# Will this change to a Trainium2 kernel pass its check?

The kernel runs 3 model parts in a row (gpt2xl, stablelm, starcoder3) on the 8 cores of one Trainium2 chip. It is written with Tile and Bass and kept as a source tree under src/, which a build step joins into one file. The check builds it, runs it in the instruction-level simulator with the race detector on, and compares the outputs with a reference. The source before the change passes.

## The change

~~~diff
--- a/src/chain.py
+++ b/src/chain.py
@@ -11,30 +11,36 @@
 FIRST, SECOND = CHUNKS
 def run(p):
     k, s, small, heads, att = p.k, p.scoped, p.small, p.heads, p.att
-    hT, vec = p.norm1.hT, p.small.first
-    own_h = p.shared.columns(FIRST, hT[0])
+    h, vec = p.norm1.columns, p.small.first
+    own_h = p.shared.columns(FIRST, p.norm1.hT)
     yield Lock(True)
-    swap = p.swap[0].exchange(side=False, more=p.shared.moves()).open()
-    p.prepare_first()
-    yield from s("qkv0", qkv.project_qk(k, FIRST, att, hT[0], heads, vec))
-    yield from s("qkv0", qkv.project_v(k, FIRST, att.v, hT[0], heads, small.value_bias))
+    p.shared.exchange.open()
+    p.shared.masks.build()
+    yield from s("qkv0", qkv.project_qk(k, FIRST, att, h, heads, vec))
+    maxima = attend.Maxima(k, heads)
+    for tile in FIRST.tiles:
+        yield from s("max0", maxima.scores(tile))
+    yield from s("qkv0", qkv.project_v(k, FIRST, att.v, h, heads, small.value_bias))
     yield from s("own0", p.shared.project(FIRST, own_h, att.shared, vec))
     yield from s("own1", p.shared.project(SECOND, p.norm1.own, att.shared, vec))
+    p.shared.exchange.send()
     yield Urgent(True)
-    yield from s("max0", attend.Maxima(k, heads).run(FIRST.tiles))
+    swap = p.swap[0].exchange().open()
+    p.pad_swaps()
+    for _ in FIRST.tiles:
+        yield from s("max0", maxima.turn())
     yield from s("mix0", attend.Mix(k, FIRST, heads, p.swap[0].sources()).run())
     p.wait_swap0 = swap.send()
     yield Lock(False)
     k.stream.issue(*p.wo.loads()[2:], after=p.wait_swap0)
+    yield Mark("swap0")
+    yield from s("own0", p.shared.attend(FIRST, p.swap[0].shared[HD:PARTS, :]))
     yield Urgent(False)
-    yield Mark("swap0")
-    yield from pause(EXCHANGE)
-    yield from s("own0", p.shared.attend(FIRST, p.swap[0].shared[HD:PARTS, :]))
+    yield from pause(0.4 * EXCHANGE)
     yield Urgent(True)
     yield from s("proj0", project(k, FIRST, p.wo, p.swap[0], p.own[0]))
     yield Mark("proj0")
-    p.small.flip()
-    p.small.rows3.rotation()
+    p.small.groups.flip()
     yield from urgent(s("ln2_0", p.norm2[0].run(p.own[0].x1, small.groups)))
     p.mlp = [mlp.Mlp(k, c, p.w, n, p.small.later) for c, n in zip(CHUNKS, p.norm2)]
     yield Mark("norm0")
--- a/src/common/exchange.py
+++ b/src/common/exchange.py
@@ -15,13 +15,13 @@
 def scatter(out, src, pattern, **sizes):
     return Move("rearrange", out, src, pattern, **sizes)
 class Exchange:
-    def __init__(self, k, moves, side=False, behind=()):
-        self.k, self.side, self.groups = k, side, [list(g) for g in (moves, behind) if g]
+    def __init__(self, k, moves, stream=None, behind=()):
+        self.k, self.stream, self.groups = k, stream, [list(g) for g in (moves, behind) if g]
     def add(self, behind):
         self.groups.append(list(behind))
     def open(self):
         outs = [m.out for g in self.groups for m in g]
-        self.block = self.k.tc.collective(replica_groups=GROUPS, shared_outs=outs, sems=len(self.groups), stream="side" if self.side else None)
+        self.block = self.k.tc.collective(replica_groups=GROUPS, shared_outs=outs, sems=len(self.groups), stream=self.stream)
         self.cc = self.block.__enter__()
         self.totals, self.left = [0] * len(self.groups), [(i, m) for i, g in enumerate(self.groups) for m in g]
         return self
@@ -40,6 +40,6 @@
     def send(self):
         self.push(len(self.left))
         return self.close()
-def exchange(k, moves, side=False):
-    return Exchange(k, moves, side).open().send()
+def exchange(k, moves, stream=None):
+    return Exchange(k, moves, stream).open().send()
 
--- a/src/common/sums.py
+++ b/src/common/sums.py
@@ -2,14 +2,14 @@
 from src.common.types import BF16, CORES, PARTS
 from src.common.weave import Lock, Until, pe
 class PartSum:
-    def __init__(self, k, name, groups, turns, width, side=False):
-        self.k, self.groups, self.turns, self.width, self.side = k, groups, turns, width, side
+    def __init__(self, k, name, groups, turns, width, stream=None):
+        self.k, self.groups, self.turns, self.width, self.stream = k, groups, turns, width, stream
         self.parts = k.arena.tile(name, [PARTS, CORES, width], BF16)
         self.exchange, self.follow, self.mark = None, [], None
     def turn_done(self, part, t):
         if t == self.turns - 2:
             yield Lock(True)
-            self.exchange = Exchange(self.k, self._moves(part), self.side, behind=self.follow).open()
+            self.exchange = Exchange(self.k, self._moves(part), self.stream, behind=self.follow).open()
             self.exchange.push(t + 1)
         elif t == self.turns - 1:
             self.exchange.push(1)
--- a/src/filler.py
+++ b/src/filler.py
@@ -9,26 +9,25 @@
 _, SECOND = CHUNKS
 def run(p):
     k, s, small, heads, att = p.k, p.scoped, p.small, p.heads, p.att
-    hT, vec = p.norm1.hT, p.small.first
+    h, vec = p.norm1.columns, p.small.first
     yield from pause(EXCHANGE)
-    p.norm1.order()
-    yield from s("qkv1", qkv.project_qk(k, SECOND, att, hT[1], heads, vec))
+    yield from s("qkv1", qkv.project_qk(k, SECOND, att, h, heads, vec))
     yield Until("swap0")
     p.prepare()
-    *down_loads, down_last = p.w.down_loads()
-    k.stream.issue(*p.w.up_loads(), down_last)
+    yield from s("order", p.norm1.order())
+    k.stream.issue(*p.w.up_loads(), *p.w.down_loads(), *p.small.later_loads())
     maxima, (t2, t3, t4, t5) = attend.Maxima(k, heads), SECOND.tiles
     yield from s("max1", maxima.run((t2, t3)))
     yield Until("proj0")
-    yield from s("qkv1", qkv.project_v(k, SECOND, att.v, hT[1], heads, small.value_bias))
+    yield from s("qkv1", qkv.project_v(k, SECOND, att.v, h, heads, small.value_bias))
     yield from s("max1", maxima.run((t4, t5)))
-    p.w.scale_bias()
     p.w2 = load2.Weights(k)
     yield Until("norm0")
-    k.stream.issue(*down_loads, after=p.norm2[0].wait)
+    p.small.flip_later()
+    p.w.scale_bias()
     yield from s("mix1", attend.Mix(k, SECOND, heads, p.swap[1].sources()).run())
     yield Lock(True)
-    wait = p.swap[1].exchange(side=True).open().send()
+    wait = p.swap[1].exchange("side").open().send()
     yield Lock(False)
     k.stream.issue(*p.w2.in_loads(), after=wait)
     yield Mark("swap1")
--- a/src/gpt2xl/attend.py
+++ b/src/gpt2xl/attend.py
@@ -3,7 +3,7 @@
 from src.gpt2xl.config import HD, OWN_HEADS, SCALE
 class Maxima:
     def __init__(self, k, heads):
-        self.k, self.heads, self.high = k, heads, {}
+        self.k, self.heads, self.high, self.waiting = k, heads, {}, []
     def scores(self, i):
         k, nc, c, heads = self.k, self.k.nc, self.k.consts, self.heads
         n, at = (i + 1) * PARTS, slice(i * PARTS, (i + 1) * PARTS)
@@ -17,12 +17,14 @@
                     nc.tensor.matmul(ps[:, b - a - PARTS : b - a], c.ident[:], c.mask_qk[:], start=False, stop=True)
                 nc.vector.tensor_reduce(high[:, h, piece : piece + 1], ps[:, : b - a], axis=ROW, op=ALU.max)
                 yield pe(b - a) + (b == n) * pe(PARTS), 0.6 * (b - a)
-        self.low = k.arena.tile("low", [PARTS, 32], BF16)
+        low = k.arena.tile("low", [PARTS, 32], BF16)
         pieces = (n - 1) // WIDE + 1
-        nc.vector.memset(self.low[:, OWN_HEADS:32], 0.0)
-        nc.vector.tensor_reduce(self.low[:, 0:OWN_HEADS], high[:, :, 0:pieces], axis=ROW, op=ALU.max, negate=True)
-    def turn(self, i, low):
+        nc.vector.memset(low[:, OWN_HEADS:32], 0.0)
+        nc.vector.tensor_reduce(low[:, 0:OWN_HEADS], high[:, :, 0:pieces], axis=ROW, op=ALU.max, negate=True)
+        self.waiting.append((i, low))
+    def turn(self):
         k, nc, heads = self.k, self.k.nc, self.heads
+        i, low = self.waiting.pop(0)
         ps = k.arena.flip()
         nc.tensor.transpose(ps[0:32, 0:PARTS], low[:], k.consts.ident[:])
         for h in range(OWN_HEADS):
@@ -33,14 +35,12 @@
                 nc.scalar.copy(out, ps[0:32, 0:PARTS])
         yield pe(PARTS), 0
     def run(self, tiles):
-        before = None
         for i in tiles:
             yield from self.scores(i)
-            if before:
-                yield from self.turn(*before)
-            before = (i, self.low)
+            if len(self.waiting) > 1:
+                yield from self.turn()
         yield 0, 1200
-        yield from self.turn(*before)
+        yield from self.turn()
 class Mix:
     def __init__(self, k, chunk, heads, send):
         self.k, self.chunk, self.heads, self.send = k, chunk, heads, send
--- a/src/gpt2xl/finish.py
+++ b/src/gpt2xl/finish.py
@@ -5,7 +5,7 @@
 class Finish:
     def __init__(self, k, chunk, own):
         self.k, self.chunk, self.own, self.every = k, chunk, own, {}
-        self.sum = PartSum(k, chunk.name("parts"), chunk.groups, chunk.turns, chunk.width, side=chunk.index == 1)
+        self.sum = PartSum(k, chunk.name("parts"), chunk.groups, chunk.turns, chunk.width, stream="side" if chunk.index else None)
         self.y = k.arena.tile(chunk.name("y0"), [PARTS, chunk.width], BF16)
     def add(self, piece=0):
         yield from self.sum.add(self.y, self.own.x1, COL, piece)
--- a/src/gpt2xl/ln1.py
+++ b/src/gpt2xl/ln1.py
@@ -13,7 +13,8 @@
         self.k, tile = k, k.arena.tile
         self.x = [tile("x", [PARTS, D], BF16) for _ in FIRST.tiles] + [tile("x_own1", [SECOND.n, D], BF16)]
         self.rows = []
-        self.hT = [tile(c.name("hT"), [PARTS, KT, c.tokens], BF16) for c in CHUNKS]
+        self.hT = tile("hT0", [PARTS, KT, FIRST.tokens], BF16)
+        self.hT1 = tile("hT1", [PARTS, KT, SECOND.tokens], BF16)
         self.own = tile("h1_own", [PARTS, KT, SECOND.n], BF16)
         self.every = tile("h1_every", [PARTS, CORES, KT, SECOND.n], BF16)
     def loads(self):
@@ -22,7 +23,7 @@
         own = x[ds(self.k.rank * SECOND.n + SECOND.start, SECOND.n), :]
         return out, Load([self.x[2]], [(self.x[2][:], own)])
     def prepare(self):
-        for t in (self.hT[0], self.own):
+        for t in (self.hT, self.own):
             self.k.nc.gpsimd.memset(t[LAST:PARTS, KT - 1, :], 0.0)
     def _stats(self, x, mv):
         v = self.k.nc.vector
@@ -73,7 +74,7 @@
                     nc.tensor.transpose(view[: rows_of(kt), i, j * PARTS : (j + 1) * PARTS], self.rows[j][:, kt * PARTS : kt * PARTS + rows_of(kt)], k.consts.ident[:])
             for i, kt in enumerate(kts):
                 r = slice(0, rows_of(kt))
-                gain, bias, out = vec.col("g_a", kt, r), vec.col("b_a", kt, r), self.hT[0][r, kt, :]
+                gain, bias, out = vec.col("g_a", kt, r), vec.col("b_a", kt, r), self.hT[r, kt, :]
                 if kt % 2:
                     nc.vector.tensor_scalar(out, view[r, i, :], gain, bias, op0=ALU.mult, op1=ALU.add)
                 else:
@@ -88,10 +89,15 @@
         temp = k.arena.tile("ln1_temp", [PARTS, full, n], F32)
         scale_shift(k, self.own[:, 0:full, :], view[:, 0:full, :], vec.cols("g_a", full), vec.cols("b_a", full), temp[:])
         nc.vector.tensor_scalar(self.own[low, full, :], view[low, full, :], vec.col("g_a", full, low), vec.col("b_a", full, low), op0=ALU.mult, op1=ALU.add)
-        self.wait = exchange(k, [gather(self.every[:].rearrange("p r k n -> p r (k n)"), self.own[:].rearrange("p k n -> p (k n)"), "R p f -> S p R f")], side=True)
+        self.wait = exchange(k, [gather(self.every[:].rearrange("p r k n -> p r (k n)"), self.own[:].rearrange("p k n -> p (k n)"), "R p f -> S p R f")], "side")
     def order(self):
-        out = self.hT[1][:].rearrange("p k (r n) -> p r k n", r=CORES)
-        half = CORES // 2
-        for r in (slice(0, half), slice(half, CORES)):
-            self.k.nc.vector.tensor_copy(out[:, r], self.every[:, r])
+        out, few = self.hT1[:].rearrange("p k (r n) -> p r k n", r=CORES), 2
+        for a in range(0, CORES, few):
+            self.k.nc.vector.tensor_copy(out[:, a : a + few], self.every[:, a : a + few])
+            yield 0, 1500
+    def columns(self, chunk, kt, tile=None):
+        if tile is None:
+            return self.every[:, :, kt, :] if chunk is SECOND else self.hT[:, kt, :]
+        at = tile * PARTS - chunk.start
+        return (self.hT1 if chunk is SECOND else self.hT)[:, kt, at : at + PARTS]
 
--- a/src/gpt2xl/plan.py
+++ b/src/gpt2xl/plan.py
@@ -17,7 +17,9 @@
         Item("ln1_temp", (KT - 1) * 64, F32, "ln1", "qkv0"),
         *[Item("ln1_" + n, w, F32, "ln1", "ln1", bufs=3) for n, w in (("bn", 24), ("mv", 3), ("newton", 4))],
         Item("ln1_sums", 2, F32, "ln1", "ln1"),
+        Item("hT0", KT * 256, BF16, "ln1", "qkv0"),
         Item("h1_every", KT * 512, BF16, "ln1", "qkv1"),
+        Item("hT1", KT * 512, BF16, "qkv0", "qkv1"),
         Item("h1_own", KT * 64, BF16, "ln1", "qkv1"),
         *[Item(n, KT * PARTS, BF16, "ln1", "qkv1") for n in ("w_q", "w_k", "w_qk")],
         *[Item(n, KT * OWN_COLS, BF16, "ln1", "qkv1") for n in ("w_v", "w_shared")],
@@ -56,7 +58,6 @@
     x1_from, h2_from = ("up0", "up0") if c.index else (proj, norm)
     rows = [
         ("avg", PARTS, F32, "ln1", norm), ("xg_own", c.width, BF16, "ln1", proj), ("x1", c.width, F32, x1_from, end),
-        ("hT", KT * c.tokens, BF16, "ln1", "qkv0" if c.index == 0 else "qkv1"),
         ("send_pair", CORES * n, BF16, att, proj), ("send_third", CORES * n, BF16, att, proj),
         ("mix_pair", CORES * n, BF16, att, proj), ("mix_third", (CORES + 1) * n, BF16, att, proj),
         ("mix_shared", n, BF16, "ln1", proj), ("mask_own", c.tokens, BF16, "ln1", "att1"), ("own_keys", c.tokens, F32, "ln1", "ln1"),
--- a/src/gpt2xl/qkv.py
+++ b/src/gpt2xl/qkv.py
@@ -17,19 +17,18 @@
     def max_rows(self, h, count):
         first = 0 if h == 1 else HD
         return slice(first, first + count)
-def project_qk(k, chunk, w, hT, heads, vec):
+def project_qk(k, chunk, w, h, heads, vec):
     nc, n = k.nc, chunk.tokens
     q, key = heads.q, heads.k
     for weights, bias, low, high in ((w.q, "b_q", q[0][LOW], q[1][HIGH]), (w.key, "b_k", key[0][LOW], key[1][HIGH]), (w.third, "b_qk", q[2][LOW], key[2][LOW])):
         ps = k.arena.acc()
-        yield from product(k, ps[:, :n], [(weights[:, kt, :], hT[:, kt, :]) for kt in range(KT)])
+        yield from product(k, ps[:, :n], [(weights[:, kt, :], h(chunk, kt)) for kt in range(KT)])
         cols = slice(chunk.start, chunk.end)
         nc.vector.tensor_scalar(low[:, cols], ps[LOW, :n], vec.col(bias, 0, LOW), None, op0=ALU.add)
         nc.scalar.activation(high[:, cols], ps[HIGH, :n], ACT.Identity, bias=vec.col(bias, 0, HIGH))
-def project_v(k, chunk, w, hT, heads, bias, tiles=None):
-    for t in tiles or chunk.tiles:
-        at = t * PARTS - chunk.start
+def project_v(k, chunk, w, h, heads, bias):
+    for t in chunk.tiles:
         ps = k.arena.acc()
-        yield from product(k, ps[:, :OWN_COLS], [(hT[:, kt, at : at + PARTS], w[:, kt, :]) for kt in range(KT)])
+        yield from product(k, ps[:, :OWN_COLS], [(h(chunk, kt, t), w[:, kt, :]) for kt in range(KT)])
         k.nc.vector.tensor_tensor(heads.v[:, t, :, 0:HD], ps[:, :OWN_COLS].rearrange("p (h e) -> p h e", e=HD), bias[:], ALU.add)
 
--- a/src/gpt2xl/shared.py
+++ b/src/gpt2xl/shared.py
@@ -1,4 +1,4 @@
-from src.common.exchange import gather
+from src.common.exchange import Exchange, gather
 from src.common.matmul import product
 from src.common.types import ACT, ALU, BF16, CORES, F32, NEG, PARTS, ROW, WIDE, ds
 from src.common.weave import pe
@@ -37,9 +37,10 @@
         self.k = k
         tile = k.arena.tile
         self.masks = Masks(k)
+        self.q = [tile(c.name("own_q"), [HD, c.n], BF16) for c in CHUNKS]
         self.own = [tile(c.name("own_kv"), [PARTS, c.n], BF16) for c in CHUNKS]
-        self.q = [tile(c.name("own_q"), [HD, c.n], BF16) for c in CHUNKS]
         self.kv = [tile(c.name("all_kv"), [PARTS, CORES, c.n], BF16) for c in CHUNKS]
+        self.exchange = Exchange(k, [gather(kv[:], own[:], "R p n -> S p R n") for kv, own in zip(self.kv, self.own)], "keys")
         self.v = tile("shared_v", [PARTS, 6, HD], BF16)
     def columns(self, c, hT):
         out = self.k.arena.tile(c.name("own_h"), [PARTS, KT, c.n], BF16)
@@ -56,8 +57,6 @@
         ps = k.arena.acc()
         yield from product(k, ps[LOW, 0:n], [(w[:, kt, PARTS : PARTS + HD], h[:, kt, :]) for kt in range(KT)], 7)
         nc.vector.tensor_scalar(self.q[c.index][:], ps[LOW, 0:n], vec.col("b_q_shared", 0, LOW), None, op0=ALU.add)
-    def moves(self):
-        return [gather(kv[:], own[:], "R p n -> S p R n") for kv, own in zip(self.kv, self.own)]
     def attend(self, c, out):
         k, nc, n, i = self.k, self.k.nc, c.n, c.index
         ident = k.consts.ident
--- a/src/gpt2xl/swap.py
+++ b/src/gpt2xl/swap.py
@@ -17,13 +17,12 @@
         self.k.nc.gpsimd.memset(self.shared[0:1, :], 1.0)
     def sources(self):
         return [self.send_pair[:], self.send_third[:]]
-    def exchange(self, side, more=()):
+    def exchange(self, stream=None):
         return Exchange(self.k, [
             scatter(self.pair[:], self.send_pair[:], PATTERN),
             scatter(self.third[0:HD, 1 : CORES + 1, :], self.send_third[:], PATTERN),
             scatter(self.third[HD:PARTS, 0:CORES, :], self.send_third[:], PATTERN),
-            *more,
-        ], side)
+        ], stream)
     def operands(self, w):
         out = [(self.pair[:, r, :], w.pair[r // 4][:, r % 4, :]) for r in range(CORES)]
         out += [(self.third[:, 2 * j + 1, :], w.third[:, j, :]) for j in range(CORES // 2)]
--- a/src/program.py
+++ b/src/program.py
@@ -30,7 +30,7 @@
         k.stream.issue(own)
         self.att = load.Attention(k)
         self.own = [load.OwnRows(k, c) for c in CHUNKS]
-        k.stream.issue(*self.att.loads(), *small.later_loads(), *(o.load() for o in self.own))
+        k.stream.issue(*self.att.loads(), small.groups.load(), *(o.load() for o in self.own))
         norm.prepare()
         self.heads = qkv.Heads(k)
         k.consts.masks()
@@ -40,11 +40,10 @@
             norm.flip_first(small.first)
             norm.flip_own(small.first)
         self.wo = load.Out(k)
-        k.stream.issue(*self.wo.loads()[:2], after=norm.wait)
+        k.stream.issue(*self.wo.loads()[:2])
         self.shared = SharedHead(k)
         self.swap = [Swap(k, c) for c in CHUNKS]
-    def prepare_first(self):
-        self.shared.masks.build()
+    def pad_swaps(self):
         self.wo.pad()
         for s in self.swap:
             s.prepare()
--- a/src/small.py
+++ b/src/small.py
@@ -48,8 +48,9 @@
         flat = self.value_bias[:].rearrange("p h e -> p (h e)")
         return [self.first.load(), Load([self.value_bias], [(flat, own.partition_broadcast(PARTS))])]
     def later_loads(self):
-        return [self.groups.load(), self.later.load(), self.groups3.load(), self.rows3.load()]
-    def flip(self):
-        for part in (self.groups, self.later, self.groups3):
+        return [self.later.load(), self.groups3.load(), self.rows3.load()]
+    def flip_later(self):
+        for part in (self.later, self.groups3):
             part.flip()
+        self.rows3.rotation()
 
--- a/src/starcoder3/out.py
+++ b/src/starcoder3/out.py
@@ -26,7 +26,7 @@
         for c in range(4):
             cols = slice(c * OUT_COL, (c + 1) * OUT_COL)
             moves.append(gather(self.out[:, :, cols], self.y[c * SLOT : c * SLOT + B], "R p c -> S p R c"))
-        self.exchange = Exchange(k, moves, side=True)
+        self.exchange = Exchange(k, moves, "side")
     def write(self, queue):
         queue.dma_start(self.k.outs[2][:, :].rearrange("s (r c) -> s r c", r=CORES), self.out[:])
 def project(k, every, w, small, x, y):
~~~

## Review

The diff adds an Item for hT0 and hT1 in src/gpt2xl/plan.py and drops the chunk row for hT, so lifetimes move. Which first and last phases do the tiles named in the diff carry?

~~~text
$ cat -n src/gpt2xl/plan.py | sed -n '1,80p'
1	from src.common.arena import Item
2	from src.common.types import BF16, CORES, F32, PARTS, WIDE
3	from src.gpt2xl.config import CHUNKS, COL, D, HD, KT, MAIN_KT, OWN_COLS, OWN_HEADS, T, UP, UP_TILES
4	def shared():
5	    out = [
6	        Item("ident", PARTS, BF16, "ln1", "end"),
7	        Item("mask_qk", PARTS, BF16, "ln1", "att1"),
8	        Item("mask_kq", PARTS, BF16, "ln1", "att1"),
9	        Item("vec_first_rows", PARTS, BF16, "ln1", "ln1"),
10	        Item("vec_first", 30, F32, "ln1", "qkv1"),
11	        Item("same32", PARTS, F32, "ln1", "qkv1"),
12	        Item("same64", PARTS, F32, "ln1", "qkv1"),
13	        Item("b_v", OWN_COLS, BF16, "ln1", "qkv1"),
14	        Item("x", D, BF16, "ln1", "ln1", bufs=2),
15	        Item("x_own1", D, BF16, "ln1", "ln1"),
16	        Item("ln1_n", D, BF16, "ln1", "qkv0", bufs=4),
17	        Item("ln1_temp", (KT - 1) * 64, F32, "ln1", "qkv0"),
18	        *[Item("ln1_" + n, w, F32, "ln1", "ln1", bufs=3) for n, w in (("bn", 24), ("mv", 3), ("newton", 4))],
19	        Item("ln1_sums", 2, F32, "ln1", "ln1"),
20	        Item("h1_every", KT * 512, BF16, "ln1", "qkv1"),
21	        Item("h1_own", KT * 64, BF16, "ln1", "qkv1"),
22	        *[Item(n, KT * PARTS, BF16, "ln1", "qkv1") for n in ("w_q", "w_k", "w_qk")],
23	        *[Item(n, KT * OWN_COLS, BF16, "ln1", "qkv1") for n in ("w_v", "w_shared")],
24	        *[Item("own_" + n, w, F32, "ln1", "qkv1") for n, w in (("ranks", 8), ("rank", 1), ("row", 1), ("step", 2))],
25	        Item("shared_v", 6 * HD, BF16, "qkv0", "att1"),
26	        Item("own_stats", 8, F32, "qkv1", "att1"),
27	        Item("own_p", 768, BF16, "qkv1", "att1"),
28	        Item("own_pt", 6 * HD, BF16, "qkv1", "att1"),
29	        Item("wo_pair0", 4 * D, BF16, "ln1", "proj1"),
30	        Item("wo_pair1", 4 * D, BF16, "ln1", "proj1"),
31	        Item("wo_third", CORES // 2 * D, BF16, "ln1", "proj1"),
32	        Item("wo_shared", D, BF16, "ln1", "proj1"),
33	        Item("w_up_tail", UP, BF16, "qkv0", "up1b"),
34	        Item("w_down_last", D, BF16, "qkv0", "down1b"),
35	        Item("v_ones", T // PARTS * OWN_HEADS * (HD + 2), BF16, "ln1", "att1"),
36	        Item("high", 2 * OWN_HEADS, F32, "qkv1", "att1", bufs=3),
37	        Item("low", 32, BF16, "qkv1", "att1", bufs=3),
38	        Item("prob", WIDE, BF16, "qkv1", "att1", bufs=4),
39	        Item("rec", OWN_HEADS, F32, "qkv1", "att1", bufs=4),
40	        Item("mix_rows", OWN_HEADS * HD, BF16, "qkv1", "att1", bufs=4),
41	        Item("ln2_m", 2, F32, "proj0", "down0", bufs=2),
42	        Item("ln2_bn", 12, F32, "proj0", "down0", bufs=2),
43	        Item("ln2", 4, F32, "proj0", "down0", bufs=2),
44	        Item("ln2_newton", 4, F32, "proj0", "down0", bufs=2),
45	        Item("ln2_rows", 2 * COL, BF16, "proj0", "down0"),
46	        Item("ln2_temp", MAIN_KT * 32, F32, "proj0", "down0"),
47	        Item("ln2_tail_temp", PARTS, F32, "proj0", "down0"),
48	    ]
49	    out += [Item(f"w_up{b}", 4 * UP, BF16, "qkv0", "up1b") for b in range(3)]
50	    out += [Item(f"w_down{i}", 2 * D, BF16, "qkv0", "down1b") for i in range(3)]
51	    return out + [Item(f"{n}{h}", T, BF16, "ln1", "att1") for n in "qk" for h in range(OWN_HEADS)]
52	LIVES = (("qkv1", "proj0", "att1", "up0", "down0", "up1"), ("att1", "proj1", "down0", "up1", "down1b", "out3"))
53	def of_chunk(c, att, proj, norm, up, down, end):
54	    n = c.n
55	    last_up = "up1b" if c.index else up
56	    x1_from, h2_from = ("up0", "up0") if c.index else (proj, norm)
57	    rows = [
58	        ("avg", PARTS, F32, "ln1", norm), ("xg_own", c.width, BF16, "ln1", proj), ("x1", c.width, F32, x1_from, end),
59	        ("hT", KT * c.tokens, BF16, "ln1", "qkv0" if c.index == 0 else "qkv1"),
60	        ("send_pair", CORES * n, BF16, att, proj), ("send_third", CORES * n, BF16, att, proj),
61	        ("mix_pair", CORES * n, BF16, att, proj), ("mix_third", (CORES + 1) * n, BF16, att, proj),
62	        ("mix_shared", n, BF16, "ln1", proj), ("mask_own", c.tokens, BF16, "ln1", "att1"), ("own_keys", c.tokens, F32, "ln1", "ln1"),
63	        ("own_query", 1, F32, "ln1", "ln1"), ("own_kv", n, BF16, "qkv0", "att1"), ("own_q", n, BF16, "qkv0", "att1"),
64	        ("all_kv", CORES * n, BF16, "qkv0", "att1"), ("own_h", KT * n, BF16, "ln1", "qkv1"), ("h2_own", MAIN_KT * n, BF16, h2_from, up),
65	        ("h2_own_tail", 4 * n, BF16, h2_from, up), ("h2", CORES * MAIN_KT * n, BF16, h2_from, last_up),
66	        ("h2_tail", CORES * n, BF16, "ln1", last_up), ("hidden", len(UP_TILES) * c.tokens, BF16, up, down),
67	        ("part", c.turns * D, BF16, "up1b" if c.index else down, end), ("y0", c.width, BF16, "up1b" if c.index else down, end),
68	        ("parts", CORES * c.width, BF16, "up1b" if c.index else down, end),
69	    ]
70	    return [Item(c.name(name), *rest) for name, *rest in rows]
71	def items():
72	    return shared() + [item for c, lives in zip(CHUNKS, LIVES) for item in of_chunk(c, *lives)]
~~~

Plan lines 36-37 give high and low the span qkv1 to att1 with three buffers, while the diff now runs maxima.scores before project_v of FIRST; lines 16, 17 and the new hT0 end at qkv0. How does src/common/arena.py, imported on line 1, place Items, and does anything wait for an earlier owner of the bytes?

~~~text
$ cat -n src/common/arena.py | sed -n '1,80p'
1	from src.common.types import BANK, BF16, F32, PARTS, size_of
2	from src.phases import INDEX
3	LIMIT = 207 * 1024
4	class Item:
5	    def __init__(self, name, elements, dtype, first, last, bufs=1):
6	        self.name, self.bufs = name, bufs
7	        self.each = (elements * size_of(dtype) + 31) // 32 * 32
8	        self.nbytes = self.each * bufs
9	        self.first, self.last = INDEX[first], INDEX[last]
10	def meet(a, b):
11	    return a.first <= b.last and b.first <= a.last
12	def first_fit(items):
13	    offsets, done, height = {}, [], 0
14	    for it in items:
15	        at = 0
16	        for other in sorted((o for o in done if meet(o, it)), key=lambda o: offsets[o.name]):
17	            if at + it.nbytes <= offsets[other.name]:
18	                break
19	            at = max(at, offsets[other.name] + other.nbytes)
20	        offsets[it.name] = at
21	        height = max(height, at + it.nbytes)
22	        done.append(it)
23	    return height, offsets
24	def place(items):
25	    tries = []
26	    for weight in (0, 1, 2, 4, 8, 16, 64):
27	        order = sorted(items, key=lambda i: (-(i.last - i.first + weight) * i.nbytes, i.name))
28	        tries.append(first_fit(order))
29	        order = sorted(items, key=lambda i: (-(i.last - i.first + 1) // (weight + 1), -i.nbytes, i.name))
30	        tries.append(first_fit(order))
31	    height, offsets = min(tries, key=lambda t: t[0])
32	    assert height <= LIMIT, f"the plan needs {height} bytes a partition"
33	    return offsets
34	class Arena:
35	    def __init__(self, tc, stack, items):
36	        self.items = {i.name: i for i in items}
37	        assert len(self.items) == len(items)
38	        self.offsets = place(items)
39	        self.pool = stack.enter_context(tc.sbuf_pool(name="arena", bufs=1))
40	        self.psum = stack.enter_context(tc.psum_pool(name="psum", bufs=2))
41	    def tile(self, name, shape, dtype):
42	        item, elements = self.items[name], 1
43	        for d in shape[1:]:
44	            elements *= d
45	        used = (elements * size_of(dtype) + 31) // 32 * 32
46	        assert used == item.each or (used < item.each and item.bufs == 1), (name, shape)
47	        return self.pool.tile(list(shape), dtype, name=name, tag=name, bufs=item.bufs, offset=self.offsets[name])
48	    def acc(self):
49	        return self.psum.tile([PARTS, BANK // 4], F32, name="acc", tag="acc", bufs=6)
50	    def flip(self, dtype=BF16):
51	        return self.psum.tile([PARTS, BANK // size_of(dtype)], dtype, name="flip" + str(size_of(dtype)), tag="flip", bufs=2)
~~~

The function place in arena.py lets Items share offsets unless their spans meet, line 11, with INDEX from src/phases.py; hT0 ends at qkv0, high and low begin at qkv1, and tile passes the offset. Whether anything waits for the earlier owner was not shown. What indexes do the phases have, and where else are phase names used?

~~~text
$ grep -rnE 'INDEX|PHASES|"qkv0"|"max0"|^(KT|D|T|OWN_HEADS|HD|CHUNKS|COL|UP|MAIN_KT|OWN_COLS|WIDE|BANK) *=|, (KT|D|OWN_HEADS) = ' src
src/starcoder3/config.py:8:KT = D // PARTS
src/starcoder3/config.py:17:COL = PREV // 4
src/chain.py:19:    yield from s("qkv0", qkv.project_qk(k, FIRST, att, hT[0], heads, vec))
src/chain.py:20:    yield from s("qkv0", qkv.project_v(k, FIRST, att.v, hT[0], heads, small.value_bias))
src/chain.py:24:    yield from s("max0", attend.Maxima(k, heads).run(FIRST.tiles))
src/common/arena.py:2:from src.phases import INDEX
src/common/arena.py:9:        self.first, self.last = INDEX[first], INDEX[last]
src/common/types.py:11:BANK = 2048
src/common/types.py:12:WIDE = 512
src/phases.py:2:    "ln1", "qkv0", "qkv1", "proj0", "att1", "up0", "proj1", "down0", "up1", "gate2", "down2", "up1b", "down1a", "down1b",
src/phases.py:5:INDEX = {name: i for i, name in enumerate(ORDER)}
src/gpt2xl/config.py:6:KT = 13
src/gpt2xl/config.py:8:OWN_HEADS = 3
src/gpt2xl/config.py:9:OWN_COLS = OWN_HEADS * HD
src/gpt2xl/config.py:11:UP = FF // CORES
src/gpt2xl/config.py:13:COL = 400
src/gpt2xl/config.py:16:MAIN_KT = 4 * BLOCKS
src/gpt2xl/config.py:34:CHUNKS = (
src/gpt2xl/plan.py:16:        Item("ln1_n", D, BF16, "ln1", "qkv0", bufs=4),
src/gpt2xl/plan.py:17:        Item("ln1_temp", (KT - 1) * 64, F32, "ln1", "qkv0"),
src/gpt2xl/plan.py:25:        Item("shared_v", 6 * HD, BF16, "qkv0", "att1"),
src/gpt2xl/plan.py:33:        Item("w_up_tail", UP, BF16, "qkv0", "up1b"),
src/gpt2xl/plan.py:34:        Item("w_down_last", D, BF16, "qkv0", "down1b"),
src/gpt2xl/plan.py:49:    out += [Item(f"w_up{b}", 4 * UP, BF16, "qkv0", "up1b") for b in range(3)]
src/gpt2xl/plan.py:50:    out += [Item(f"w_down{i}", 2 * D, BF16, "qkv0", "down1b") for i in range(3)]
src/gpt2xl/plan.py:59:        ("hT", KT * c.tokens, BF16, "ln1", "qkv0" if c.index == 0 else "qkv1"),
src/gpt2xl/plan.py:63:        ("own_query", 1, F32, "ln1", "ln1"), ("own_kv", n, BF16, "qkv0", "att1"), ("own_q", n, BF16, "qkv0", "att1"),
src/gpt2xl/plan.py:64:        ("all_kv", CORES * n, BF16, "qkv0", "att1"), ("own_h", KT * n, BF16, "ln1", "qkv1"), ("h2_own", MAIN_KT * n, BF16, h2_from, up),
src/stablelm/config.py:13:COL = D // 4
src/stablelm/config.py:15:MAIN_KT = 15
~~~

The same arena line 47 hands an explicit offset to pool.tile, so a wait for an earlier owner of the bytes likely lies in the library. Which file and lines of the Tile library treat the offset of a pool tile, overlap, and the release of a tile?

~~~text
$ grep -rnE 'offset: |overlap|def (tile|release|collective|sbuf_pool)|releas.*(wait|order|before|after)' lib/concourse
(library or docs, not printed)
~~~

Phase indexes run ln1 0, qkv0 1, qkv1 2, proj0 3, att1 4, and plan lines 36-37 start high and low at 2. The library grep pointed to tile_rust.pyi:111-174 and tile_pool_deps_rust.pyi:15 without stating the wait. Which docs lines say what a tile at an explicit offset does to an older tile still read later?

~~~text
$ grep -rnE 'offset=|same (bytes|offset|memory)|earlier tile|older tile|released tile|stale|stream=|streams' docs
(library or docs, not printed)
~~~

The docs grep pointed to programming-models/02-tile.md:48: tiles at hand-set offsets may overlap, and a first write waits for tiles written earlier there. What becomes of an older tile still read after that first write was cut off. What does the rest of that section say?

~~~text
$ grep -rnE '^.*Tiles with offsets may overlap.{0,100}|[Ff]irst write|overlapping tile|offset tile|stream.{0,20}collective|collective.{0,40}stream' docs/trainium-docs/programming-models/02-tile.md
(library or docs, not printed)
~~~

The same docs hit placed the section on tile offsets at line 48 of 02-tile.md, but grep cut the line short. What is the full rule for overlapping tiles, for a reader of the older tile placed after the first write of the newer one, and for the release of a tile?

~~~text
$ cat -n docs/trainium-docs/programming-models/02-tile.md | sed -n '26,80p'
(library or docs, not printed)
~~~

Tile docs line 48 answers: for a tile placed with offset=, the first write waits for the last use of any tile whose earlier write went to those bytes. If high or low lies on hT0, maxima.scores before project_v waits for project_v, while PSUM tag acc has six buffers in arena.py line 49. Which Items and sizes from src/starcoder3, seen in the phase-name grep, compete for these bytes?

~~~text
$ grep -rnE 'Item\(|^ +\("|^ +\*\[|^[A-Z_, ]+ = ' src/starcoder3
src/starcoder3/config.py:2:B, D, PREV = 24, 3072, 2048
src/starcoder3/config.py:3:PAST = 1408
src/starcoder3/config.py:4:HD, KV, GROUP = 128, 2, 12
src/starcoder3/config.py:5:HEADS = KV * GROUP
src/starcoder3/config.py:6:EPS = 1e-05
src/starcoder3/config.py:7:SCALE = 0.088388348
src/starcoder3/config.py:8:KT = D // PARTS
src/starcoder3/config.py:9:OWN = 24
src/starcoder3/config.py:10:ODD = OWN // 2
src/starcoder3/config.py:11:SEQS = B // CORES
src/starcoder3/config.py:12:PAIRS = SEQS * KV
src/starcoder3/config.py:13:QC = D // CORES
src/starcoder3/config.py:14:KC = KV * HD // CORES
src/starcoder3/config.py:15:TILES = PAST // PARTS
src/starcoder3/config.py:16:SLOT = 32
src/starcoder3/config.py:17:COL = PREV // 4
src/starcoder3/config.py:18:IN = QC + 2 * KC
src/starcoder3/config.py:19:IN_COL = IN // 4
src/starcoder3/config.py:20:OUT_COL = QC // 4
src/starcoder3/config.py:21:BLOCKS = COL // PARTS
src/starcoder3/config.py:24:SHARDS = {
src/starcoder3/plan.py:6:        Item("avg3", PARTS, F32, "ln1", "down1b"),
src/starcoder3/plan.py:7:        Item("bias_rows", 2 * QC + 2 * KC, BF16, "ln1", "out3"),
src/starcoder3/plan.py:8:        Item("ones_row", SLOT, BF16, "ln1", "out3"),
src/starcoder3/plan.py:9:        Item("cos_sin", 2, BF16, "ln1", "qkv3"),
src/starcoder3/plan.py:10:        Item("turn_m", PARTS, BF16, "ln1", "qkv3"),
src/starcoder3/plan.py:11:        Item("turn_s", PARTS, BF16, "ln1", "qkv3"),
src/starcoder3/plan.py:12:        *[Item(f"w_in3_{i}", KT // 2 * IN, BF16, "up1", "qkv3") for i in range(2)],
src/starcoder3/plan.py:13:        *[Item(f"w_o3_{i}", HEADS // 2 * QC, BF16, "up1b", "out3") for i in range(2)],
src/starcoder3/plan.py:14:        Item("k_raw", TILES * PARTS, BF16, "up1", "down1b", bufs=3),
src/starcoder3/plan.py:15:        Item("k_t", PAIRS * (PAST + 4), BF16, "down2", "att3"),
src/starcoder3/plan.py:16:        Item("v3", PAIRS * TILES * PARTS, BF16, "down2", "att3"),
src/starcoder3/plan.py:17:        Item("n3_rows", PREV // 4, BF16, "up1b", "down1b"),
src/starcoder3/plan.py:18:        Item("n3_temp", 16 * ODD, F32, "up1b", "down1b"),
src/starcoder3/plan.py:19:        Item("h3_own", KT * ODD, BF16, "up1b", "qkv3"),
src/starcoder3/plan.py:20:        Item("h3_every", CORES * KT * ODD, BF16, "up1b", "qkv3"),
src/starcoder3/plan.py:21:        Item("h3", KT * SLOT, BF16, "up1b", "qkv3"),
src/starcoder3/plan.py:22:        Item("qkv_own", IN_COL, BF16, "down1b", "att3"),
src/starcoder3/plan.py:23:        Item("q_rows", CORES * QC, BF16, "down1b", "att3"),
src/starcoder3/plan.py:24:        Item("k_rows", CORES * KC, BF16, "down1b", "att3"),
(61 lines in all)
~~~

The large starcoder3 Items printed begin at up1 or later, outside high and low at 2 to 4; avg3, bias_rows, ones_row and others span both; the list was cut at plan.py line 24. Which Items of src/stablelm, seen in the phase-name grep, are live from ln1 to att1 and could decide which bytes high, low and hT0 take?

~~~text
$ grep -rnE 'Item\(|^ +\("|^ +\*\[|^(B|D|T|FF|UP|COL|KT|TILES|PREV|CORES|MAIN_KT|BLOCKS|[A-Z_, ]+) = ' src/stablelm
src/stablelm/config.py:2:T, D, FF = 192, 2048, 5632
src/stablelm/config.py:3:PREV = 1600
src/stablelm/config.py:4:REPEAT = D - PREV
src/stablelm/config.py:5:EPS = 1e-06
src/stablelm/config.py:6:OWN = T // CORES
src/stablelm/config.py:7:SLOT = 32
src/stablelm/config.py:8:HID = FF // CORES
src/stablelm/config.py:9:TILES = HID // PARTS
src/stablelm/config.py:10:HALF = HID - TILES * PARTS
src/stablelm/config.py:11:TURNS = 2
src/stablelm/config.py:12:TURN = OWN // TURNS
src/stablelm/config.py:13:COL = D // 4
src/stablelm/config.py:14:BLOCKS, PREV_COL, TAIL = 3, 400, 16
src/stablelm/config.py:15:MAIN_KT = 15
src/stablelm/config.py:16:SPLIT = REPEAT - PREV_COL
src/stablelm/config.py:17:SHARDS = {
src/stablelm/plan.py:6:        Item("avg2_a", PARTS, F32, "ln1", "up1"),
src/stablelm/plan.py:7:        Item("avg2_b", PARTS, F32, "ln1", "up1"),
src/stablelm/plan.py:8:        Item("x2", COL, BF16, "ln1", "down1b"),
src/stablelm/plan.py:9:        Item("n2_rows", PREV_COL, BF16, "up1", "up1"),
src/stablelm/plan.py:10:        Item("n2_temp", 12 * OWN, F32, "up1", "up1"),
src/stablelm/plan.py:11:        Item("h2s_own", MAIN_KT * OWN, BF16, "up1", "gate2"),
src/stablelm/plan.py:12:        Item("h2s_tail", 4 * OWN, BF16, "up1", "gate2"),
src/stablelm/plan.py:13:        Item("h2s_dup16", OWN, BF16, "up1", "gate2"),
src/stablelm/plan.py:14:        Item("h2s_dup48", OWN, BF16, "up1", "gate2"),
src/stablelm/plan.py:15:        Item("h2s", CORES * MAIN_KT * OWN, BF16, "up1", "gate2"),
src/stablelm/plan.py:16:        Item("h2s_mixed", CORES * OWN, BF16, "up1", "gate2"),
src/stablelm/plan.py:17:        Item("w_in2_dup", 3 * 2 * HID, BF16, "up0", "gate2"),
src/stablelm/plan.py:18:        Item("w_in2_mixed", 2 * HID, BF16, "up0", "gate2"),
src/stablelm/plan.py:19:        Item("tanh2", T, F32, "gate2", "gate2", bufs=2),
src/stablelm/plan.py:20:        Item("silu2", T, F32, "gate2", "gate2", bufs=2),
src/stablelm/plan.py:21:        Item("hidden2", (TILES + 1) * TURNS * PARTS, BF16, "up1", "down2"),
src/stablelm/plan.py:22:        Item("part2", TURNS * D, BF16, "down2", "down1b"),
src/stablelm/plan.py:23:        Item("parts2", CORES * COL, BF16, "down2", "down1b"),
src/stablelm/plan.py:24:        Item("y1", COL, BF16, "down2", "qkv3"),
src/stablelm/plan.py:26:    out += [Item(f"w_in2_{b}", 4 * 2 * HID, BF16, "att1", "gate2") for b in range(3)]
src/stablelm/plan.py:27:    out += [Item(f"w_down2_{i}", 3 * D, BF16, "up0", "down2") for i in range(2)]
src/stablelm/plan.py:28:    return out + [Item("n2_" + n, s, F32, "up1", "up1") for n, s in (("bn", 12), ("a", 2), ("b", 2), ("stats", 4), ("stats_newton", 4))]
~~~

The stablelm and starcoder3 rows include w_in2 at att1, index 4, which meets the span of high; the printed rows do not fix whether high lies on hT0. The diff moves later.flip past norm0 in the filler. Which reads of p.small.later, made in the chain around Mark norm0, come before or after it?

~~~text
$ cat -n src/chain.py | sed -n '20,75p'
20	    yield from s("qkv0", qkv.project_v(k, FIRST, att.v, hT[0], heads, small.value_bias))
21	    yield from s("own0", p.shared.project(FIRST, own_h, att.shared, vec))
22	    yield from s("own1", p.shared.project(SECOND, p.norm1.own, att.shared, vec))
23	    yield Urgent(True)
24	    yield from s("max0", attend.Maxima(k, heads).run(FIRST.tiles))
25	    yield from s("mix0", attend.Mix(k, FIRST, heads, p.swap[0].sources()).run())
26	    p.wait_swap0 = swap.send()
27	    yield Lock(False)
28	    k.stream.issue(*p.wo.loads()[2:], after=p.wait_swap0)
29	    yield Urgent(False)
30	    yield Mark("swap0")
31	    yield from pause(EXCHANGE)
32	    yield from s("own0", p.shared.attend(FIRST, p.swap[0].shared[HD:PARTS, :]))
33	    yield Urgent(True)
34	    yield from s("proj0", project(k, FIRST, p.wo, p.swap[0], p.own[0]))
35	    yield Mark("proj0")
36	    p.small.flip()
37	    p.small.rows3.rotation()
38	    yield from urgent(s("ln2_0", p.norm2[0].run(p.own[0].x1, small.groups)))
39	    p.mlp = [mlp.Mlp(k, c, p.w, n, p.small.later) for c, n in zip(CHUNKS, p.norm2)]
40	    yield Mark("norm0")
41	    yield from pause(EXCHANGE)
42	    yield Until("swap1")
43	    p.mlp[0].prepare()
44	    yield from s("up0", p.mlp[0].up())
45	    yield Until("proj1")
46	    finish = p.finish = Finish(k, FIRST, p.own[0])
47	    finish.sum.follow, finish.sum.mark = p.norm2[1].moves(), "rows1"
48	    yield from s("down0", p.mlp[0].down(finish.sum.turn_done))
49	    yield Mark("sum0")
50	    yield from pause(SUM)
51	    yield Urgent(True)
52	    yield from s("norm2", finish.add())
53	    yield from s("norm2", p.stable.run(finish.y, small, finish.store()))
54	    yield Urgent(False)
55	    p.w3, p.cache = load3.Weights(k), Cache(k)
56	    k.stream.issue(*p.w2.down_loads(), after=p.stable.wait)
57	    for pair in range(3):
58	        p.cache.load_keys(pair)
59	    k.stream.issue(*p.w3.in_loads())
60	    p.w2.pad()
61	    yield from s("gate2", p.mlp2.gate_up())
62	    yield Mark("gate2")
63	    yield from s("down2", p.mlp2.down(p.finish2.sum.turn_done))
64	    finish.write(k.nc.sync)
65	    p.finish2.residual(finish.rows_of_all())
66	    yield from tail.run(p)
~~~

Chain lines 39-44 answer the later question: mlp up0 comes after Until swap1, and the diff's filler calls flip_later before Mark swap1. The keys exchange drops its returned wait and shared.attend reads all_kv. What does the library's collective, called in the exchange.py hunk, say of streams and waits on shared_outs?

~~~text
$ grep -rnE '\bstream\b.*(collective|block|sem|name|order|None)|shared_outs' lib/concourse/tile_rust.pyi
(nothing)
~~~

That pattern found nothing in tile_rust.pyi, so the stream and the shared_outs wait of the keys exchange stay open. The reduce into high before project_v weighs most. Which PSUM tag does Maxima.scores of src/gpt2xl/attend.py, in the diff, take per head, and can six banks fill before high is first written?

~~~text
$ cat -n src/gpt2xl/attend.py | sed -n '1,48p'
1	from src.common.types import ACT, ALU, BF16, CORES, F32, PARTS, ROW, WIDE
2	from src.common.weave import pe
3	from src.gpt2xl.config import HD, OWN_HEADS, SCALE
4	class Maxima:
5	    def __init__(self, k, heads):
6	        self.k, self.heads, self.high = k, heads, {}
7	    def scores(self, i):
8	        k, nc, c, heads = self.k, self.k.nc, self.k.consts, self.heads
9	        n, at = (i + 1) * PARTS, slice(i * PARTS, (i + 1) * PARTS)
10	        high = self.high[i] = k.arena.tile("high", [PARTS, OWN_HEADS, 2], F32)
11	        for h in range(OWN_HEADS):
12	            for piece, a in enumerate(range(0, n, WIDE)):
13	                b = min(a + WIDE, n)
14	                ps = k.arena.acc()
15	                nc.tensor.matmul(ps[:, : b - a], heads.q[h][:, at], heads.k[h][:, a:b], start=True, stop=b < n)
16	                if b == n:
17	                    nc.tensor.matmul(ps[:, b - a - PARTS : b - a], c.ident[:], c.mask_qk[:], start=False, stop=True)
18	                nc.vector.tensor_reduce(high[:, h, piece : piece + 1], ps[:, : b - a], axis=ROW, op=ALU.max)
19	                yield pe(b - a) + (b == n) * pe(PARTS), 0.6 * (b - a)
20	        self.low = k.arena.tile("low", [PARTS, 32], BF16)
21	        pieces = (n - 1) // WIDE + 1
22	        nc.vector.memset(self.low[:, OWN_HEADS:32], 0.0)
23	        nc.vector.tensor_reduce(self.low[:, 0:OWN_HEADS], high[:, :, 0:pieces], axis=ROW, op=ALU.max, negate=True)
24	    def turn(self, i, low):
25	        k, nc, heads = self.k, self.k.nc, self.heads
26	        ps = k.arena.flip()
27	        nc.tensor.transpose(ps[0:32, 0:PARTS], low[:], k.consts.ident[:])
28	        for h in range(OWN_HEADS):
29	            out = heads.q[h][heads.max_rows(h, 32), i * PARTS : (i + 1) * PARTS]
30	            if h == 1:
31	                nc.vector.tensor_copy(out, ps[0:32, 0:PARTS])
32	            else:
33	                nc.scalar.copy(out, ps[0:32, 0:PARTS])
34	        yield pe(PARTS), 0
35	    def run(self, tiles):
36	        before = None
37	        for i in tiles:
38	            yield from self.scores(i)
39	            if before:
40	                yield from self.turn(*before)
41	            before = (i, self.low)
42	        yield 0, 1200
43	        yield from self.turn(*before)
44	class Mix:
45	    def __init__(self, k, chunk, heads, send):
46	        self.k, self.chunk, self.heads, self.send = k, chunk, heads, send
47	        self.last = chunk.tiles[-1]
48	    def scores(self, h, j):
~~~

Attend.py lines 14-18 answer: each score takes one acc bank, three heads for each of two tiles with one piece each, so six banks can fill before high is written. Offsets of high, low and hT0 and the keys-stream wait remain open. Does the check show the build stopping on a cycle between high and project_v?

## Verdict

1. The diff runs maxima.scores for FIRST before project_v, which still reads hT0. Before, Maxima.run came after project_v (src/chain.py 20, 24).
2. Plan lines 36-37 still start high and low at qkv1; the diff ends hT0 at qkv0. The function meet (arena.py 10-11) therefore lets high and low share bytes with hT0, although all three are now live together.
3. Per the Tile page, the first write of a tile placed with offset= waits for the last use of any tile whose earlier write went to those bytes. If high or low lies on hT0, its write waits for project_v's last matmul.
4. attend.py 14-18 takes one acc bank per score: 3 heads times 2 tiles makes 6, and arena.py 49 gives acc 6. With the reduces held, project_v gets no bank: a cycle. The actual offsets were not worked out, since the lists of Items were printed only in part; the overlap is likely, not proven.
5. hT1 now starts at qkv0, but its first write is order(), after swap0. It meets high and low at qkv1, so they cannot share bytes. Closed.
6. flip_later moves after norm0. Chain lines 42-44 run up0 after Until swap1, and the filler flips before Mark swap1. Closed.
7. The keys exchange drops its returned wait, and shared.attend reads all_kv; no line read shows what guards it. Open, weighed lower.
8. The heaviest risk is step 4: the build likely refuses the kernel with a deadlock.

Forecast: deadlock.

## The check

~~~text
tile_stack_gpt2xl_stablelm_starcoder3.py: 47 modules, 2133 lines
E   concourse.bass_interp.DeadlockException: Deadlock detected!
E   Tile high_520 (needed by I-524, InstTensorReduce from src/gpt2xl/attend.py:18) is waiting for a slot of tag 'high' (without tag= or offset=, a tile's tag is its name) of pool 'arena' (bufs=3); live tiles on the bytes of that tag's free slots: hT0_110.
E   Tile acc_560 (needed by I-561, InstMatmult from src/common/matmul.py:5) is waiting for a slot of tag 'acc' (without tag= or offset=, a tile's tag is its name) of pool 'psum' (bufs=6); all of that tag's slots are held by acc_521, acc_526, acc_531, acc_541, acc_546, acc_551.
E   If the tiles on a line above must be live at the same time, raise bufs= for their tag or give some of them another tag.
E   If tiles on the same bytes must be live at the same time, give one of them other bytes, for example with offset= or a larger ring window.
Core 0 deadlocked waiting for tile slot high_520 (space=SB, bytes=4096, tag=Some("high_arena_95")) in I-524
Core 0 deadlocked waiting for tile slot acc_560 (space=PSUM, bytes=262144, tag=Some("acc_psum_98")) in I-561
(cores stuck: [0]; every core's waits and its program are in check.log)
1 failed
~~~

## Finding the cause

The check answers yes: high_520 finds hT0_110 on its bytes while acc_560 finds six acc banks held. Plan rows high and low, printed with span qkv1 to att1, begin one phase after their new first writes. Does starting both at qkv0 remove the cycle, and does the rest of the changed kernel then pass?

The message says high_520, written by the reduce at src/gpt2xl/attend.py:18, waits because hT0_110 is live on its bytes, and acc_560, needed by a matmul in src/common/matmul.py:5, waits while six acc tiles are held. The change puts maxima.scores for both FIRST tiles between project_qk and project_v in src/chain.py. The plan still starts high and low at qkv1 and ends hT0 at qkv0, so meet in src/common/arena.py finds no shared phase and place may overlap them. The reduce into high waits for project_v's last read of hT0; the six score tiles keep their banks until their reduces run; project_v then gets no bank, so hT0 is never released. The row of low has the same too-late start, though the message names high.

~~~diff
--- a/src/gpt2xl/plan.py
+++ b/src/gpt2xl/plan.py
@@ -35,8 +35,8 @@
         Item("w_up_tail", UP, BF16, "qkv0", "up1b"),
         Item("w_down_last", D, BF16, "qkv0", "down1b"),
         Item("v_ones", T // PARTS * OWN_HEADS * (HD + 2), BF16, "ln1", "att1"),
-        Item("high", 2 * OWN_HEADS, F32, "qkv1", "att1", bufs=3),
-        Item("low", 32, BF16, "qkv1", "att1", bufs=3),
+        Item("high", 2 * OWN_HEADS, F32, "qkv0", "att1", bufs=3),
+        Item("low", 32, BF16, "qkv0", "att1", bufs=3),
         Item("prob", WIDE, BF16, "qkv1", "att1", bufs=4),
         Item("rec", OWN_HEADS, F32, "qkv1", "att1", bufs=4),
         Item("mix_rows", OWN_HEADS * HD, BF16, "qkv1", "att1", bufs=4),
~~~

The build likely orders the kernel, since high and low now meet hT0 at qkv0 and must lie on other bytes, so the reduces free the acc banks before project_v. The plan likely stays within its limit, and the outputs likely match. The keys-stream wait was not read and is the remaining doubt.

~~~text
tile_stack_gpt2xl_stablelm_starcoder3.py: 47 modules, 2133 lines
Relative error of output 0 in the simulator: 3.961e-03
Relative error of output 1 in the simulator: 5.584e-03
Relative error of output 2 in the simulator: 6.183e-03
1 passed
~~~

## Why

The change put maxima.scores for both FIRST tiles ahead of project_v in src/chain.py, while src/gpt2xl/plan.py still started high and low at qkv1, after hT0's end at qkv0, so meet in src/common/arena.py allowed high to lie on hT0. At the build, Tile's scheduler reported high_520, needed by the reduce at src/gpt2xl/attend.py:18, waiting while hT0_110 was live on its bytes, and acc_560 waiting while six acc tiles held all slots. project_v still had to read hT0; the message does not name acc_560's caller. With high and low starting at qkv0 the check passed; one patch moved both, so the runs do not isolate low. In these sources, high with a span apart from hT0's held where project_v preceded the FIRST scores and failed where it followed; with spans that meet, the latter order held.

Read before the verdict: src/gpt2xl/plan.py:1-80, src/common/arena.py:1-80, docs/trainium-docs/programming-models/02-tile.md:26-80, src/chain.py:20-75, src/gpt2xl/attend.py:1-48.
